# Will this change to a Trainium2 kernel pass its check?

The kernel runs 3 model parts in a row (cnx2, whispe, mpt1b) on the 8 cores of one Trainium2 chip. It is written with Tile and Bass and kept as a source tree under src/, which a build step joins into one file. The check builds it, runs it in the instruction-level simulator with the race detector on, and compares the outputs with a reference. The source before the change passes.

## The change

~~~diff
--- a/src/cnx2/conv.py
+++ b/src/cnx2/conv.py
@@ -7,15 +7,15 @@
     k.dve.tensor_scalar(k.t("c_sel")[:ROWS, :], k.t("c_iota")[:ROWS, :], k.t("c_shift")[:ROWS, :], None, EQ)
 def offsets(k):
     k.pool.iota(k.t("c_iota")[:], pattern=[[1, ROWS]], base=0, channel_multiplier=-1, allow_small_or_imprecise_dtypes=True)
-def diagonals(k, taps, taps_b):
-    d, ident = k.t("c_diag"), k.t("ident")
-    by_g = taps_b.rearrange("p (j g) -> p g j", j=TAPS)
+def diagonals(k):
+    d, ident, taps = k.t("c_diag"), k.t("ident"), k.t("c_taps")
+    k.dve.tensor_copy(k.t("c_tapsf")[:], taps[:])
     for g in range(G):
         if g not in (3, 7):
-            k.pool.affine_select(d[:, g, :, :], spread(by_g[:, g, :].unsqueeze(2), [P, TAPS, P]), pattern=[[0, TAPS], [-1, P]], compare_op=EQ, fill=0.0, base=0, channel_multiplier=1)
+            k.pool.affine_select(d[:, g, :, :], spread(taps[:, :, g].unsqueeze(2), [P, TAPS, P]), pattern=[[0, TAPS], [-1, P]], compare_op=EQ, fill=0.0, base=0, channel_multiplier=1)
             continue
         for j in range(TAPS):
-            k.act.activation(d[:, g, j, :], ident[:], COPY, scale=taps[:, j * G + g : j * G + g + 1])
+            k.act.activation(d[:, g, j, :], ident[:], COPY, scale=k.t("c_tapsf")[:, j, g : g + 1])
         if g == 3:
             yield
 def turn(k):
@@ -24,7 +24,7 @@
         ps = k.bank(half, [P, G // 2, ROWS], F32, "turn")
         for i in range(G // 2):
             g = half * (G // 2) + i
-            k.pe.matmul(ps[:, i, :], x[:, g * P : (g + 1) * P], sel[:ROWS, :], start=True, stop=True)
+            k.pe.matmul(ps[:, i, :], x[:, g::8], sel[:ROWS, :], start=True, stop=True)
         (k.act.copy if half else k.dve.tensor_copy)(xT[:, half * 4 : half * 4 + 4, :], ps[:])
 def convolve(k):
     xT, d, halves = k.t("c_xT"), k.t("c_diag"), []
--- a/src/cnx2/grn.py
+++ b/src/cnx2/grn.py
@@ -2,12 +2,14 @@
 from src.cnx2.config import EPS, F, H
 from src.common.state import ADD, AX, F32, MUL, P, POW
 COPY = mybir.ActivationFunctionType.Copy
+def sizes(k, at):
+    ss, size = k.t("c_ss"), k.t("c_g")[:, 0:F]
+    k.dve.tensor_tensor(size[:, at], ss[:, 0, at], ss[:, 1, at], ADD)
+    k.pool.tensor_tensor(size[:, at], size[:, at], k.t("half")[:, at], POW)
 def scale(k, x, grn, fill):
-    ss, g, hid, every = k.t("c_ss"), k.t("c_g"), k.t("c_hid"), k.t("rx_grn")
+    g, hid, every = k.t("c_g"), k.t("c_hid"), k.t("rx_grn")
     size, total, mean, own, share, factor = g[:, 0:F], g[:, 4:5], g[:, 5:6], g[0:1, 6:7], g[:, 8 : 8 + F], g[:, 12 : 12 + F]
-    for at in (slice(0, 3), slice(3, 4)):
-        k.dve.tensor_tensor(size[:, at], ss[:, 0, at], ss[:, 1, at], ADD)
-        k.pool.tensor_tensor(size[:, at], size[:, at], k.t("half")[:, at], POW)
+    sizes(k, slice(2, 4))
     k.dve.reduce_sum(total, size, AX)
     ps = k.bank(0, [P, 16], F32, "grn")
     k.pe.matmul(ps[0:1, 0:1], total, k.t("ones_f")[:, 0:1], start=True, stop=True)
--- a/src/cnx2/plan.py
+++ b/src/cnx2/plan.py
@@ -4,11 +4,11 @@
 from src.cnx2.config import C, F, G, HALO, HID, OWN, ROWS, T, TAPS
 from src.common import columns, rows
 from src.common.state import BF, F32, P, spread, whole
-TAP_VECTORS = ("cnx2_taps0",)
-VECTORS = ("cnx2_g_a0", "cnx2_b_a0", "cnx2_b_up0", "cnx2_grn0")
+WIDTHS = (G, G, F, F)
 def plan(p):
-    columns.plan(p, "ct", TAPS * G, "conv")
-    columns.plan(p, "cv", 2 * G + 2 * F, "grn")
+    p.add("c_taps", [P, TAPS, G], BF, "start", "conv")
+    p.add("c_tapsf", [P, TAPS, G], F32, "start", "conv")
+    columns.plan(p, "cv", WIDTHS, "grn")
     p.add("c_x", [ROWS, C], BF, "start", "conv")
     p.add("c_shift", [P, 1], F32, "start", "conv")
     p.add("c_iota", [P, ROWS], F32, "start", "conv")
@@ -29,7 +29,7 @@
     p.add("c_hid", [P, F, T], BF, "up", "tail")
     p.add("c_junk", [P, 384], BF, "up", "up")
     p.add("c_ss", [P, 2, F], F32, "up", "grn")
-    p.add("c_g", [P, 24], F32, "grn", "grn")
+    p.add("c_g", [P, 24], F32, "up", "grn")
     p.add("c_part", [P, 2, 4, 512], BF, "down", "norm1")
     p.add("c_partt", [P, 2, 2, 512], BF, "tail", "attn")
     p.add("c_y0", [P, C], BF, "norm1", "scores")
@@ -43,18 +43,19 @@
         whole(k, "c_shift", spread(table[bass.ds(k.pid, 1), :], [P, 1])),
     ]
 def up_loads(k):
-    return [whole(k, "c_wup", k.ins["cnx2_w_up0"][:, :].rearrange("(g p) f -> p g f", p=P))]
+    return [whole(k, "c_wup", k.ins["cnx2_w_up0"][:, :].rearrange("(p g) f -> p g f", p=P))]
 def scale_loads(k):
     return [
         whole(k, "c_ls", spread(k.ins["cnx2_ls0"][:].unsqueeze(0), [P, C])),
         whole(k, "c_lrow", k.ins["cnx2_b_down0"][:].unsqueeze(0)),
     ]
 def down_loads(k):
-    return [whole(k, "c_wdn", k.ins["cnx2_w_down0"][:, :].rearrange("(f p) c -> p f c", p=P))]
+    return [whole(k, "c_wdn", k.ins["cnx2_w_down0"][:, :].rearrange("(p f) c -> p f c", p=P))]
 def residual_loads(k):
     x, r = k.ins["cnx2_x"], k.t("c_xr")
     return [[(r, r[16 * at : 16 * at + 16, :], x[bass.ds(k.pid * 16 + 128 * i, 16), :]) for at, i in enumerate((4, 5, 4, 5, 0, 1, 2, 3))]]
-def views(k, names):
-    v = [k.ins[n] for n in names]
-    return [x[:].rearrange("(n p) -> n p", p=P) if len(x.shape) == 1 else x[:, :].rearrange("j (g p) -> (j g) p", p=P) for x in v]
+def taps(k):
+    return k.ins["cnx2_taps0"][:, :].rearrange("j (p g) -> p j g", p=P)
+def vectors(k):
+    return [columns.view(k, f"cnx2_{n}") for n in ("g_a0", "b_a0", "b_up0", "grn0")]
 
--- a/src/cnx2/up.py
+++ b/src/cnx2/up.py
@@ -13,7 +13,7 @@
             for f, n, ps in tiles:
                 for i in range(4):
                     g = 4 * chunk + i
-                    last = k.pe.matmul(ps[:], w[:, g, f * P : (f + 1) * P], hT[:, chunk, 4 * n : 4 * n + 4, i, :], start=g == 0, stop=g == 7)
+                    last = k.pe.matmul(ps[:], w[:, g, f::F], hT[:, chunk, 4 * n : 4 * n + 4, i, :], start=g == 0, stop=g == 7)
         if wave:
             meanwhile()
         for f, n, ps in tiles:
--- a/src/common/columns.py
+++ b/src/common/columns.py
@@ -1,28 +1,21 @@
-from src.common.state import BF, F32, P
-def plan(p, name, rows, last):
-    p.add(f"{name}_rows", [rows, P], BF, "start", "tail")
-    p.add(f"{name}_b", [P, rows], BF, "start", last)
-    p.add(f"{name}_f", [P, rows], F32, "start", last)
+from src.common.state import BF, P
+def plan(p, name, widths, last):
+    p.add(name, [P, sum(widths)], BF, "start", last)
 def copies(k, name, vectors):
-    rows, at, out = k.t(f"{name}_rows"), 0, []
+    tile, at, out = k.t(name), 0, []
     for v in vectors:
-        out.append((rows, rows[at : at + v.shape[0], :], v))
-        at += v.shape[0]
+        out.append((tile, tile[:, at : at + v.shape[1]], v))
+        at += v.shape[1]
     return out
 def load(k, name, vectors, engine):
     for _, out, src in copies(k, name, vectors):
         engine.dma_start(out, src)
-def turn(k, name, vectors, bank):
-    rows = k.t(f"{name}_rows")
-    total = sum(v.shape[0] for v in vectors)
-    ps = k.bank(bank, [P, total], BF, f"{name}_ps")
-    k.pe.transpose(ps[:], rows[:total, :], k.t("ident")[:total, :total])
-    wide, narrow = k.t(f"{name}_f"), k.t(f"{name}_b")
-    k.dve.tensor_copy(narrow[:, :total], ps[:])
-    k.dve.tensor_copy(wide[:, :total], ps[:])
-    spans, at = [], 0
-    for v in vectors:
-        spans.append(slice(at, at + v.shape[0]))
-        at += v.shape[0]
-    return [wide[:, s] for s in spans], [narrow[:, s] for s in spans]
+def parts(k, name, widths):
+    tile, at, out = k.t(name), 0, []
+    for n in widths:
+        out.append(tile[:, at : at + n])
+        at += n
+    return out
+def view(k, name):
+    return k.ins[name][:].rearrange("(p n) -> p n", p=P)
 
--- a/src/common/exchange.py
+++ b/src/common/exchange.py
@@ -1,7 +1,7 @@
 from src.common import deliver
 from src.common.state import BF, F32, P
 GROUPS = [list(range(8))]
-COUNT = 24
+COUNT = 23
 def plan(p):
     p.add("rx_a", [P, 6144], BF, "start", "end")
     p.add("rx_b", [P, 4096], BF, "start", "end")
@@ -10,10 +10,11 @@
     p.add("rx_y0", [P, 1024], BF, "start", "end")
     p.add("rx_mix", [P, 8, P], BF, "start", "end")
     p.add("rx_crit", [P, 512], BF, "start", "end")
-    p.add("rx_n3", [P, 8, 2, 64], BF, "start", "end")
+    p.add("rx_n3", [P, 8, 64], BF, "start", "end")
+    p.add("rx_y1", [P, 8, 64], BF, "start", "end")
     p.add("rx_mix3", [P, 8, P], BF, "start", "end")
     p.add("rx_y2", [64, 8, 256], BF, "start", "end")
-BUFFERS = ("rx_a", "rx_b", "rx_c", "rx_grn", "rx_y0", "rx_mix", "rx_crit", "rx_n3", "rx_mix3", "rx_y2")
+BUFFERS = ("rx_a", "rx_b", "rx_c", "rx_grn", "rx_y0", "rx_mix", "rx_crit", "rx_n3", "rx_y1", "rx_mix3", "rx_y2")
 class Exchange:
     def __init__(self, k):
         self.k, self.used = k, 0
--- a/src/common/gains.py
+++ b/src/common/gains.py
@@ -4,7 +4,7 @@
     ps = k.bank(bank, [P, n], F32, "gains")
     for f in range(n):
         for g in range(w.shape[1]):
-            k.pe.matmul(ps[:, f : f + 1], w[:, g, f * P : (f + 1) * P], shift[:, g : g + 1], start=g == 0, stop=g == w.shape[1] - 1)
+            k.pe.matmul(ps[:, f : f + 1], w[:, g, f::n], shift[:, g : g + 1], start=g == 0, stop=g == w.shape[1] - 1)
     k.dve.tensor_tensor(out, ps[:], own, ADD)
 def scale(k, w, gain):
     return [lambda g=g: k.dve.tensor_scalar(w[:, g, :], w[:, g, :], gain[:, g : g + 1], None, MUL) for g in range(w.shape[1])]
--- a/src/common/rows.py
+++ b/src/common/rows.py
@@ -18,14 +18,14 @@
     k.act.activation(n[at, 512:1024], halves[1], IDENTITY, bias=shift, scale=rstd)
     k.dve.tensor_scalar(n[at, 0:512], halves[0], mean, rstd, SUB, MUL)
     return n[at, :]
-def turn(k, rows, at, banks, outs):
+def turn(k, rows, at, banks, outs, runs=False):
     n = rows.shape[0]
     ident = k.t("ident")[at, at]
     for i, bank in enumerate(banks):
         ps = k.bank(bank, [P, 4, n], BF, "turn")
         for j in range(4):
             g = 4 * i + j
-            k.pe.transpose(ps[:, j, :], rows[:, g * P : (g + 1) * P], ident)
+            k.pe.transpose(ps[:, j, :], rows[:, g * P : (g + 1) * P] if runs else rows[:, g::8], ident)
         for out, cols in outs:
             (k.act.copy if i else k.dve.tensor_copy)(out[:, 4 * i : 4 * i + 4, :], ps[:, :, cols])
 
--- a/src/common/stream.py
+++ b/src/common/stream.py
@@ -1,6 +1,6 @@
 from concourse import mybir
 SYNC = mybir.DependencyInfo(mybir.DependencyClass.Sync, mybir.DependencyReason.DATA)
-RING = 32
+RING = 12
 PER_COPY = 16
 class Stream:
     def __init__(self, k):
--- a/src/mpt1b/plan.py
+++ b/src/mpt1b/plan.py
@@ -1,18 +1,17 @@
 from src.common import columns
 from src.common.state import BF, F32, P, whole
 from src.mpt1b.config import B, CHUNKS, COLS, E, G, HPC, PAIRS, PAST, RUN
-VECTORS = ("mpt1b_g_a",)
-ROWS = 2 * G
+WIDTHS = (G, G)
 def plan(p):
-    p.add("m_wraw", [P, 2 * G, 3, COLS], BF, "grn", "turn")
-    p.add("m_w", [P, G, 3, COLS], BF, "turn", "qkv3")
-    p.add("m_wtmp", [P, 3, COLS], F32, "turn", "turn")
+    p.add("m_wraw", [P, 2, G, 3, COLS], BF, "attn", "crit")
+    p.add("m_w", [P, G, 3, COLS], BF, "oproj", "qkv3")
+    p.add("m_wtmp", [P, 3, COLS], F32, "oproj", "crit")
     p.add("m_wo", [P, 2 * G, COLS], BF, "oproj", "oproj3")
-    turned = (("start", "norm0", "norm0"), ("up", "grn", "norm1"), ("up", "norm1", "turn"), ("grn", "turn", "turn"))
+    turned = (("start", "norm0", "norm0"), ("up", "grn", "grn"), ("up", "tail", "norm1"), ("down", "turn", "turn"))
     for i, (loaded, begin, end) in enumerate(turned):
         p.add(f"m_k{i}", [P, CHUNKS // 4, RUN, E], BF, loaded, end)
         p.add(f"m_kT{i}", [E, PAIRS // 4, PAST], BF, begin, "scores")
-        p.add(f"m_v{i}", [P, PAIRS // 4, E], BF, "attn" if i < 3 else "oproj", "mix")
+        p.add(f"m_v{i}", [P, PAIRS // 4, E], BF, "oproj" if i < 2 else "norm3", "mix")
     p.add("m_slope", [PAIRS, 1], BF, "start", "norm1")
     p.add("m_nslope", [PAIRS, 1], F32, "start", "norm1")
     p.add("m_alibi", [PAIRS, PAST + 1], F32, "start", "scores")
@@ -35,12 +34,12 @@
     return [whole(k, f"m_k{i}", past[i]) for i in quarters]
 def weight_loads(k):
     w = k.t("m_wraw")
-    return [[(w, w[:, :, i, :], k.ins[f"mpt1b_w_{n}"][:, :].rearrange("(g p) f -> p g f", p=P)) for i, n in enumerate("qkv")]]
+    return [[(w, w[:, :, :, i, :], k.ins[f"mpt1b_w_{n}"][:, :].rearrange("(s p g) f -> p s g f", p=P, s=2)) for i, n in enumerate("qkv")]]
 def value_loads(k, quarters):
     past = k.ins["mpt1b_v_past"]
     return [whole(k, f"m_v{i}", past[i * B // 4 : (i + 1) * B // 4, :, :, :].rearrange("b h s e -> s (b h) e")) for i in quarters]
 def project_loads(k):
     return [whole(k, "m_wo", k.ins["mpt1b_w_o"][:, :].rearrange("(g p) f -> p g f", p=P))]
-def views(k):
-    return [k.ins[v][:].rearrange("(n p) -> n p", p=P) for v in VECTORS]
+def vectors(k):
+    return [k.ins["mpt1b_g_a"][s * 1024 : s * 1024 + 1024].rearrange("(p n) -> p n", p=P) for s in range(2)]
 
--- a/src/mpt1b/qkv.py
+++ b/src/mpt1b/qkv.py
@@ -1,24 +1,24 @@
 from concourse import bass
 from src.common.state import ADD, BF, F32, MUL, P
 from src.mpt1b.config import B, E, G, HPC, SCALE
-def joins(k, gain):
+def joins(k, top, bottom):
     raw, w, tmp = k.t("m_wraw"), k.t("m_w"), k.t("m_wtmp")
     def step(g):
-        k.dve.tensor_scalar(tmp[:], raw[:, g, :, :], gain[:, g : g + 1], None, MUL)
-        k.dve.scalar_tensor_tensor(w[:, g, :, :], raw[:, G + g, :, :], gain[:, G + g : G + g + 1], tmp[:], MUL, ADD)
-    return [lambda *engine, g=g: step(g) for g in range(G)]
+        k.dve.tensor_scalar(tmp[:], raw[:, 0, g, :, :], top[:, g : g + 1], None, MUL)
+        k.dve.scalar_tensor_tensor(w[:, g, :, :], raw[:, 1, g, :, :], bottom[:, g : g + 1], tmp[:], MUL, ADD)
+    return [lambda g=g: step(g) for g in range(G)]
 def qkv(k, n3, bank):
     ps = k.bank(bank, [E, 3 * HPC, B], F32, "qkv")
     for i in range(3):
         for hd in range(HPC):
             for g in range(G):
-                k.pe.matmul(ps[:, i * HPC + hd, :], k.t("m_w")[:, g, i, hd * E : hd * E + E], n3[:, :, 0, 8 * g : 8 * g + 8], start=g == 0, stop=g == G - 1)
+                k.pe.matmul(ps[:, i * HPC + hd, :], k.t("m_w")[:, g, i, hd * E : hd * E + E], n3[:, :, 8 * g : 8 * g + 8], start=g == 0, stop=g == G - 1)
     q, kk, v = (ps[:, i * HPC : i * HPC + HPC, :] for i in range(3))
     k.act.mul(k.t("m_qT")[:], q, SCALE)
     k.dve.tensor_scalar(k.t("m_qs")[:], q, SCALE, None, MUL)
     k.dve.tensor_tensor(k.t("m_qk")[:].rearrange("p b h -> p h b"), k.t("m_qs")[:], kk, MUL)
     k.act.copy(k.t("m_vT")[:].rearrange("p b h -> p h b"), v)
-def residual(k, n3):
-    own = n3[:, :, 1, bass.ds(k.pid_dve % 4 * 16, 16)].rearrange("p r (g j) -> p r g j", j=8)
+def residual(k, y):
+    own = y[:, :, bass.ds(k.pid_dve % 4 * 16, 16)].rearrange("p r (g j) -> p r g j", j=8)
     k.dve.tensor_copy(k.t("m_y1")[:].rearrange("p g (r j) -> p r g j", j=8), own)
 
--- a/src/schedule.py
+++ b/src/schedule.py
@@ -24,7 +24,7 @@
     cplan.plan(p)
     wplan.plan(p)
     mplan.plan(p)
-    columns.plan(p, "wm", wplan.ROWS + mplan.ROWS, "crit")
+    columns.plan(p, "wm", wplan.WIDTHS + mplan.WIDTHS, "crit")
     return p
 def run(tc, ins, outs):
     plan = plan_all()
@@ -32,10 +32,10 @@
     with tc.sbuf_pool(name="arena", bufs=1) as sbuf, tc.psum_pool(name="banks", bufs=1) as psum:
         k = Ctx(tc, ins, outs, Arena(plan, sbuf, psum))
         with exchange.Exchange(k) as x, tc.manual_schedule():
-            c_grn, wv = front(k, x)
             keys = kcache.turns(k, (4, 5))
-            y0 = first_layer(k, x, c_grn, keys)
-            second_layer(k, x, y0, columns.turn(k, "wm", wv, 4), keys)
+            front(k, x)
+            y0 = first_layer(k, x, keys)
+            second_layer(k, x, y0, keys)
             last_part(k, x)
 def pieces(t, c, n):
     return t[:, : c * 32 * n].rearrange("p (c r g t) -> p c r g t", c=c, r=8, g=4)
@@ -46,19 +46,17 @@
     for i, step in enumerate(steps):
         step("dve" if i % 2 else "act")
 def front(k, x):
-    taps_v, cv, wv = cplan.views(k, cplan.TAP_VECTORS), cplan.views(k, cplan.VECTORS), wplan.views(k) + mplan.views(k)
-    columns.load(k, "ct", taps_v, k.act)
+    k.act.dma_start(k.t("c_taps")[:], cplan.taps(k))
     k.pid = k.sp.partition_id()
     k.stream.window("front", cplan.front_loads(k) + cplan.up_loads(k) + mplan.key_loads(k, (0,)))
     consts.make(k)
     conv.offsets(k)
-    consts.warm(k, 8, 6)
-    columns.load(k, "cv", cv, k.act)
+    consts.warm(k, 14, 6)
+    columns.load(k, "cv", cplan.vectors(k), k.act)
     kcache.slopes(k, k.act)
-    small = consts.loads(k) + cplan.residual_loads(k) + cplan.scale_loads(k) + [columns.copies(k, "wm", wv)]
-    k.stream.window("small", small)
-    (taps,), (taps_b,) = columns.turn(k, "ct", taps_v, 7)
-    diagonals = conv.diagonals(k, taps, taps_b)
+    vectors = wplan.vectors(k) + mplan.vectors(k)
+    k.stream.window("small", consts.loads(k) + cplan.residual_loads(k) + cplan.scale_loads(k) + [columns.copies(k, "wm", vectors)])
+    diagonals = conv.diagonals(k)
     next(diagonals)
     conv.selection(k)
     conv.turn(k)
@@ -66,40 +64,39 @@
     consts.make_rest(k)
     halves = conv.convolve(k)
     n = rows.normalize(k, "c_n", halves, slice(0, 96), 1e-6)
-    rows.turn(k, n, slice(0, 96), (4, 5), [(k.t("c_h"), slice(0, 96))])
+    rows.turn(k, n, slice(0, 96), (4, 5), [(k.t("c_h"), slice(0, 96))], runs=True)
     gather_groups(k, x, pieces(k.t("rx_a"), 2, 96), k.t("c_h"))
-    (c_ga, _, c_bup, c_grn), (_, c_ba, _, _) = columns.turn(k, "cv", cv, 7)
+    c_ga, c_ba, c_bup, _ = columns.parts(k, "cv", cplan.WIDTHS)
     gains.bias(k, k.t("c_bup")[:], k.t("c_wup"), c_ba, c_bup, 6)
     for step in gains.scale(k, k.t("c_wup"), c_ga):
         step()
     consts.table(k, GELU)
-    return c_grn, wv
-def first_layer(k, x, c_grn, keys):
+def first_layer(k, x, keys):
     alternate(keys[:8])
-    consts.warm(k, 12, 6)
     def window(after):
         loads = cplan.down_loads(k) + mplan.key_loads(k, (1, 2)) + wplan.attention_loads(k)
         k.stream.window("up", loads, after)
-    last = up.up(k, pieces(k.t("rx_a"), 2, 96), window, lambda: finish.bias_rows(k))
+    def between():
+        finish.bias_rows(k)
+        grn.sizes(k, slice(0, 2))
+    up.up(k, pieces(k.t("rx_a"), 2, 96), window, between)
     consts.table(k, EXP)
-    k.stream.window("grn", mplan.key_loads(k, (3,)) + mplan.weight_loads(k), last)
     def meanwhile():
-        for step in keys[8:14]:
+        for step in keys[8:16]:
             step("act")
         for step in down.fold_scale(k):
             step()
-    grn.scale(k, x, c_grn, meanwhile)
+    grn.scale(k, x, columns.parts(k, "cv", cplan.WIDTHS)[3], meanwhile)
     part, recv = k.t("c_part"), k.t("rx_b")[:].rearrange("p (h i c) -> p h i c", h=2, i=4)
-    y0 = finish.begin(k, slice(64, 128), (6, 7))
     for half in range(2):
         for i in range(4):
-            down.down(k, part, half, i, i, i)
+            first = down.down(k, part, half, i, i, i)
+            if half == i == 0:
+                k.stream.window("down", mplan.key_loads(k, (3,)), first)
         x.scatter_rows(recv[:, half, :, :].rearrange("p i c -> p (i c)"), part[:, half, :, :].rearrange("p i c -> p (i c)"))
-    return y0
-def second_layer(k, x, y0, vectors, keys):
-    wide, narrow = vectors
-    g_a, _, g_m, _, b_q, b_k, b_v, b_up, m_g = wide
-    b_a, b_m = narrow[1], narrow[3]
+    return finish.begin(k, slice(64, 128), (6, 7))
+def second_layer(k, x, y0, keys):
+    g_a, b_a, g_m, b_m, _, _, _, b_up, top, bottom = columns.parts(k, "wm", wplan.WIDTHS + mplan.WIDTHS)
     partt, recvt = k.t("c_partt"), k.t("rx_c")[:, :2048].rearrange("p (h i c) -> p h i c", h=2, i=2)
     for half in range(2):
         for i in range(2):
@@ -107,13 +104,14 @@
     consts.cast(k)
     kcache.alibi(k)
     k.pid_dve = k.dve.partition_id()
-    qkv.bias(k, b_a, k.t("wm_f")[:, 32:35], 4)
+    qkv.bias(k, b_a, k.t("wm")[:, 32:35], 4)
     for step in gains.scale(k, k.t("w_wqkv")[:].rearrange("p g n e -> p g (n e)"), g_a):
         step()
+    alternate(keys[16:22])
     recv = k.t("rx_b")[:].rearrange("p (h i c) -> p h i c", h=2, i=4)
     for half in range(2):
         finish.sums(k, y0, half, recv[:, half, :, :])
-    n = rows.normalize(k, "w_n1", y0, OWN, 1e-5, lambda: keys[14]("act"))
+    n = rows.normalize(k, "w_n1", y0, OWN, 1e-5, lambda: alternate(keys[22:24]))
     rows.turn(k, n, OWN, (0, 1), [(k.t("w_h1"), LOW)])
     h1T = pieces(k.t("rx_a"), 2, 64)
     gather_groups(k, x, h1T, k.t("w_h1"))
@@ -121,54 +119,65 @@
         k.act.copy(k.t("c_y0")[OWN, 512 * half : 512 * half + 512], ps)
     x.scatter_rows(recvt.rearrange("p h i c -> p (h i c)"), partt[:].rearrange("p h i c -> p (h i c)"))
     x.gather_rows(k.t("rx_y0")[:], k.t("c_y0")[64:80, :])
-    joins = mqkv.joins(k, m_g)
-    for i, step in enumerate(keys[15:]):
-        step("act")
-        if i < len(joins):
-            joins[i]()
+    for i, step in enumerate(keys[24:]):
+        step("dve" if i % 3 else "act")
     last = qkv.project(k, h1T)
-    k.stream.window("attn", wplan.project_loads(k) + wplan.forward_loads(k) + mplan.value_loads(k, (0, 1, 2)), last)
+    k.stream.window("attn", wplan.project_loads(k) + wplan.forward_loads(k) + mplan.weight_loads(k), last)
     qkv.finish(k)
     qkv.turn_v(k, 5)
-    yt = finish.begin(k, slice(0, 32), (2, 3))
-    for half in range(2):
-        finish.sums(k, yt, half, recvt[:, half, :, :])
-        k.act.copy(k.t("c_yt")[64:96, 512 * half : 512 * half + 512], yt[half])
     attn.attend(k)
     x.scatter(k.t("rx_mix")[:], k.t("w_mix")[:].rearrange("p s a t -> p s (a t)"))
     k.pool.tensor_copy(k.t("c_y0")[LOW, :], k.t("rx_y0")[LOW, :])
     consts.table(k, GELU)
     gains.bias(k, k.t("w_bup")[:], k.t("w_wup"), b_m, b_up, 7)
     x2 = oproj.begin(k, (0, 1))
+    yt = finish.begin(k, slice(0, 32), (2, 3))
+    for half in range(2):
+        finish.sums(k, yt, half, recvt[:, half, :, :])
+        k.act.copy(k.t("c_yt")[64:96, 512 * half : 512 * half + 512], yt[half])
     for step in gains.scale(k, k.t("w_wup"), g_m):
         step()
+    joins = mqkv.joins(k, top, bottom)
+    for step in joins[:2]:
+        step()
+    consts.warm(k, 6, 7)
     first = oproj.project(k, x2, k.t("rx_mix"))
-    k.stream.window("oproj", mplan.value_loads(k, (3,)) + mplan.project_loads(k), first)
+    k.stream.window("oproj", mplan.value_loads(k, (0, 1)), first)
+    joins[2]()
     n = rows.normalize(k, "w_n2", x2, slice(0, 128), 1e-5)
     rows.turn(k, n, slice(0, 128), (4, 5), [(k.t("w_h2c"), LOW), (k.t("w_h2o"), OWN)])
     ffn.up_crit(k, (2, 3))
     oproj.keep(k, x2)
+    joins[3]()
+    joins[4]()
     ffn.down_crit(k, 6)
     x.scatter_tokens(k.t("rx_crit")[:], k.t("w_partc")[:])
     gather_groups(k, x, pieces(k.t("rx_b"), 2, 64), k.t("w_h2o"))
+    joins[5]()
     y1c = wfinish.begin(k, (0, 1), 0, 8, k.t("pick_b")[:])
     wfinish.crit_sums(k, y1c, k.t("rx_crit")[:])
     n = rows.normalize(k, "w_n3", y1c, slice(0, 8), 1e-5)
     n3T = k.t("w_n3T")
     rows.turn(k, n, slice(0, 8), (4, 5), [(n3T[:, 0, :, :], slice(0, 8))])
+    x.gather(k.t("rx_n3")[:], n3T[:, 0, :, :].rearrange("p g j -> p (g j)"))
     k.act.copy(k.t("w_y1c")[:, 0:512], y1c[0])
     k.dve.tensor_copy(k.t("w_y1c")[:, 512:1024], y1c[1])
-    rows.turn(k, k.t("w_y1c")[:], slice(0, 8), (6, 7), [(n3T[:, 1, :, :], slice(0, 8))])
-    x.gather(k.t("rx_n3")[:].rearrange("p r a t -> p r (a t)"), n3T[:].rearrange("p a g j -> p (a g j)"))
+    rows.turn(k, k.t("w_y1c")[:], slice(0, 8), (6, 7), [(n3T[:, 1, :, :], slice(0, 8))], runs=True)
+    x.gather(k.t("rx_y1")[:], n3T[:, 1, :, :].rearrange("p g j -> p (g j)"))
+    for step in joins[6:]:
+        step()
 def last_part(k, x):
     h2T, part = pieces(k.t("rx_b"), 2, 64), k.t("w_part")
     recv = k.t("rx_c")[:].rearrange("p (h i c) -> p h i c", h=2, i=4)
-    for f in range(4):
-        ffn.up(k, f, h2T, 2 + f % 2)
-    consts.table(k, EXP)
+    for f in range(3):
+        first = ffn.up(k, f, h2T, 2 + f % 2)
+        if f == 0:
+            k.stream.window("ffn", mplan.value_loads(k, (2, 3)) + mplan.project_loads(k), first)
     n3 = k.t("rx_n3")
     mqkv.qkv(k, n3, 6)
-    mqkv.residual(k, n3)
+    ffn.up(k, 3, h2T, 3)
+    consts.table(k, EXP)
+    mqkv.residual(k, k.t("rx_y1"))
     deliver.rows(k, x, k.t("tx_0")[:], k.t("c_y0"), 4, k.outs[0][:512, :])
     deliver.rows(k, x, k.t("tx_1")[:], k.t("c_yt"), 2, k.outs[0][512:, :])
     scores.scores(k, 4, 5)
@@ -186,11 +195,12 @@
     send(1)
     moproj.project(k, ps, k.t("rx_mix3"))
     x.gather(k.t("rx_y2")[:], k.t("m_own")[:])
-    k.sp.dma_start(k.outs[2][:, :], k.t("rx_y2")[:].rearrange("b r c -> b (r c)"))
     y1 = wfinish.begin(k, (4, 5), 64, 64, k.t("ident_f")[:, 64:])
     for half in range(2):
         finish.sums(k, y1, half, recv[:, half, :, :])
         at = slice(512 * half, 512 * half + 512)
         (k.dve.tensor_copy if half else k.act.copy)(k.t("w_y1")[OWN, at], y1[half])
+        if half:
+            k.sp.dma_start(k.outs[2][:, :], k.t("rx_y2")[:].rearrange("b r c -> b (r c)"))
         deliver.rows(k, x, k.t("rx_a")[:, :4096].rearrange("p (i c) -> p i c", i=4), k.t("w_y1"), 4, k.outs[1][:, :], at)
 
--- a/src/whispe/ffn.py
+++ b/src/whispe/ffn.py
@@ -7,7 +7,7 @@
     for f in range(F):
         ps = k.bank(banks[f % 2], [P, 64], F32, "upc")
         for g in range(G):
-            k.pe.matmul(ps[:], w[:, g, f * P : (f + 1) * P], h[:, g, :], start=g == 0, stop=g == G - 1)
+            k.pe.matmul(ps[:], w[:, g, f::F], h[:, g, :], start=g == 0, stop=g == G - 1)
         k.act.activation(hid[:, f, :], ps[:], GELU, bias=k.t("w_bup")[:, f : f + 1])
 def down_crit(k, bank):
     w, hid = k.t("w_wdn"), k.t("w_hidc")
@@ -20,7 +20,7 @@
     ps = k.bank(bank, [P, T], F32, "up")
     for g in range(G):
         rhs = h2T[:, g // 4, :, g % 4, :].rearrange("p r (i q) -> p i r q", q=16)
-        last = k.pe.matmul(ps[:], k.t("w_wup")[:, g, f * P : (f + 1) * P], rhs, start=g == 0, stop=g == G - 1)
+        last = k.pe.matmul(ps[:], k.t("w_wup")[:, g, f::F], rhs, start=g == 0, stop=g == G - 1)
     k.act.activation(k.t("w_hid")[:, f, :], ps[:], GELU, bias=k.t("w_bup")[:, f : f + 1])
     return last
 def down(k, half, i, bank, copy):
--- a/src/whispe/plan.py
+++ b/src/whispe/plan.py
@@ -1,8 +1,7 @@
 from src.common import columns, rows
 from src.common.state import BF, F32, P, whole
 from src.whispe.config import C, F, G, HID, HPC, OWN, R, T
-VECTORS = ("whispe_g_a", "whispe_b_a", "whispe_g_m", "whispe_b_m", "whispe_b_q", "whispe_b_k", "whispe_b_v", "whispe_b_up")
-ROWS = 4 * G + 3 + F
+WIDTHS = (G, G, G, G, 1, 1, 1, F)
 def plan(p):
     p.add("w_wqkv", [P, G, 3, P], BF, "up", "qkv")
     p.add("w_wo", [P, 8, C], BF, "qkv", "oproj")
@@ -36,7 +35,7 @@
     p.add("w_y1", [P, C], BF, "end", "end")
 def attention_loads(k):
     w = k.t("w_wqkv")
-    return [[(w, w[:, :, i, :], k.ins[f"whispe_w_{n}"][:, :].rearrange("(g p) f -> p g f", p=P)) for i, n in enumerate("qkv")]]
+    return [[(w, w[:, :, i, :], k.ins[f"whispe_w_{n}"][:, :].rearrange("(p g) f -> p g f", p=P)) for i, n in enumerate("qkv")]]
 def project_loads(k):
     return [
         whole(k, "w_wo", k.ins["whispe_w_o"][:, :].rearrange("(r p) c -> p r c", p=P)),
@@ -45,9 +44,9 @@
     ]
 def forward_loads(k):
     return [
-        whole(k, "w_wup", k.ins["whispe_w_up"][:, :].rearrange("(g p) f -> p g f", p=P)),
-        whole(k, "w_wdn", k.ins["whispe_w_down"][:, :].rearrange("(f p) c -> p f c", p=P)),
+        whole(k, "w_wup", k.ins["whispe_w_up"][:, :].rearrange("(p g) f -> p g f", p=P)),
+        whole(k, "w_wdn", k.ins["whispe_w_down"][:, :].rearrange("(p f) c -> p f c", p=P)),
     ]
-def views(k):
-    return [k.ins[v][:].rearrange("(n p) -> n p", p=P) for v in VECTORS]
+def vectors(k):
+    return [columns.view(k, f"whispe_{n}") for n in ("g_a", "b_a", "g_m", "b_m", "b_q", "b_k", "b_v", "b_up")]
 
~~~

## Review

The diff rewrites plan lifetimes such as c_g from "up" and m_wraw from "attn" to "crit", and the calls in src/schedule.py. What is the order of phases, and which calls stand around the changed windows in src/schedule.py?

~~~text
$ cat -n src/schedule.py | sed -n '1,80p'
1	from concourse import mybir
2	from src.cnx2 import conv, down, finish, grn, up
3	from src.cnx2 import plan as cplan
4	from src.common import columns, consts, deliver, exchange, gains, rows
5	from src.common.arena import Arena, Plan
6	from src.common.state import Ctx
7	from src.mpt1b import kcache, mix, scores
8	from src.mpt1b import oproj as moproj
9	from src.mpt1b import plan as mplan
10	from src.mpt1b import qkv as mqkv
11	from src.whispe import attn, ffn, oproj, qkv
12	from src.whispe import finish as wfinish
13	from src.whispe import plan as wplan
14	STAGES = (
15	    "start conv norm0 up grn down tail norm1 turn qkv attn oproj norm2 crit norm3 ffn qkv3 scores softmax mix oproj3 end"
16	).split()
17	OWN, LOW = slice(64, 128), slice(0, 64)
18	EXP, GELU = mybir.ActivationFunctionType.Exp, mybir.ActivationFunctionType.Gelu_apprx_tanh
19	def plan_all():
20	    p = Plan(STAGES)
21	    consts.plan(p)
22	    exchange.plan(p)
23	    deliver.plan(p)
24	    cplan.plan(p)
25	    wplan.plan(p)
26	    mplan.plan(p)
27	    columns.plan(p, "wm", wplan.ROWS + mplan.ROWS, "crit")
28	    return p
29	def run(tc, ins, outs):
30	    plan = plan_all()
31	    print("SBUF bytes a partition:", plan.place())
32	    with tc.sbuf_pool(name="arena", bufs=1) as sbuf, tc.psum_pool(name="banks", bufs=1) as psum:
33	        k = Ctx(tc, ins, outs, Arena(plan, sbuf, psum))
34	        with exchange.Exchange(k) as x, tc.manual_schedule():
35	            c_grn, wv = front(k, x)
36	            keys = kcache.turns(k, (4, 5))
37	            y0 = first_layer(k, x, c_grn, keys)
38	            second_layer(k, x, y0, columns.turn(k, "wm", wv, 4), keys)
39	            last_part(k, x)
40	def pieces(t, c, n):
41	    return t[:, : c * 32 * n].rearrange("p (c r g t) -> p c r g t", c=c, r=8, g=4)
42	def gather_groups(k, x, out, own):
43	    for c in range(2):
44	        x.gather(out[:, c, :, :, :].rearrange("p r g t -> p r (g t)"), own[:, 4 * c : 4 * c + 4, :].rearrange("p g t -> p (g t)"))
45	def alternate(steps):
46	    for i, step in enumerate(steps):
47	        step("dve" if i % 2 else "act")
48	def front(k, x):
49	    taps_v, cv, wv = cplan.views(k, cplan.TAP_VECTORS), cplan.views(k, cplan.VECTORS), wplan.views(k) + mplan.views(k)
50	    columns.load(k, "ct", taps_v, k.act)
51	    k.pid = k.sp.partition_id()
52	    k.stream.window("front", cplan.front_loads(k) + cplan.up_loads(k) + mplan.key_loads(k, (0,)))
53	    consts.make(k)
54	    conv.offsets(k)
55	    consts.warm(k, 8, 6)
56	    columns.load(k, "cv", cv, k.act)
57	    kcache.slopes(k, k.act)
58	    small = consts.loads(k) + cplan.residual_loads(k) + cplan.scale_loads(k) + [columns.copies(k, "wm", wv)]
59	    k.stream.window("small", small)
60	    (taps,), (taps_b,) = columns.turn(k, "ct", taps_v, 7)
61	    diagonals = conv.diagonals(k, taps, taps_b)
62	    next(diagonals)
63	    conv.selection(k)
64	    conv.turn(k)
65	    next(diagonals, None)
66	    consts.make_rest(k)
67	    halves = conv.convolve(k)
68	    n = rows.normalize(k, "c_n", halves, slice(0, 96), 1e-6)
69	    rows.turn(k, n, slice(0, 96), (4, 5), [(k.t("c_h"), slice(0, 96))])
70	    gather_groups(k, x, pieces(k.t("rx_a"), 2, 96), k.t("c_h"))
71	    (c_ga, _, c_bup, c_grn), (_, c_ba, _, _) = columns.turn(k, "cv", cv, 7)
72	    gains.bias(k, k.t("c_bup")[:], k.t("c_wup"), c_ba, c_bup, 6)
73	    for step in gains.scale(k, k.t("c_wup"), c_ga):
74	        step()
75	    consts.table(k, GELU)
76	    return c_grn, wv
77	def first_layer(k, x, c_grn, keys):
78	    alternate(keys[:8])
79	    consts.warm(k, 12, 6)
80	    def window(after):
~~~

The stages stand in lines 14-16: crit precedes norm3, and the diff runs joins[6:] after the w_n3 steps while m_wraw, m_wtmp and wm end at crit. From the Arena import in line 5: how does the arena place tiles, and what orders two tiles that share bytes?

~~~text
$ cat -n src/common/arena.py | sed -n '1,80p'
1	from concourse import mybir
2	SBUF_BYTES = 207 * 1024
3	BANK = 2048
4	SIZE = {mybir.dt.bfloat16: 2, mybir.dt.float32: 4}
5	class Spec:
6	    def __init__(self, name, shape, dtype, first, last):
7	        self.name, self.shape, self.dtype, self.first, self.last = name, list(shape), dtype, first, last
8	        n = SIZE[dtype]
9	        for d in shape[1:]:
10	            n *= d
11	        self.bytes = -(-n // 32) * 32
12	        self.offset = None
13	    def meets(self, other):
14	        return self.first <= other.last and other.first <= self.last
15	class Plan:
16	    def __init__(self, stages):
17	        self.order = {s: i for i, s in enumerate(stages)}
18	        self.specs = {}
19	    def add(self, name, shape, dtype, first, last):
20	        assert name not in self.specs, name
21	        self.specs[name] = Spec(name, shape, dtype, self.order[first], self.order[last])
22	    def _first_fit(self, order):
23	        done = []
24	        for s in order:
25	            at = 0
26	            for o in sorted((o for o in done if o.meets(s)), key=lambda o: o.offset):
27	                if at + s.bytes <= o.offset:
28	                    break
29	                at = max(at, o.offset + o.bytes)
30	            s.offset = at
31	            done.append(s)
32	        return max(s.offset + s.bytes for s in done)
33	    def place(self):
34	        specs = list(self.specs.values())
35	        keys = (
36	            lambda s: (-(s.last - s.first) * s.bytes, s.name),
37	            lambda s: (-s.bytes, s.first - s.last, s.name),
38	            lambda s: (s.first - s.last, -s.bytes, s.name),
39	            lambda s: (-(s.bytes // 4096), s.first - s.last, s.name),
40	            lambda s: (s.first, -s.last, -s.bytes, s.name),
41	            lambda s: (-s.last, s.first, -s.bytes, s.name),
42	        )
43	        best = min(range(len(keys)), key=lambda i: self._first_fit(sorted(specs, key=keys[i])))
44	        top = self._first_fit(sorted(specs, key=keys[best]))
45	        assert top <= SBUF_BYTES, f"the plan needs {top} bytes of each partition"
46	        return top
47	class Arena:
48	    def __init__(self, plan, sbuf, psum):
49	        self.plan, self.sbuf, self.psum, self.made = plan, sbuf, psum, {}
50	    def get(self, name):
51	        if name not in self.made:
52	            s = self.plan.specs[name]
53	            self.made[name] = self.sbuf.tile(s.shape, s.dtype, name=name, offset=s.offset)
54	        return self.made[name]
55	    def bank(self, first, shape, dtype=mybir.dt.float32, name="ps"):
56	        return self.psum.tile(list(shape), dtype, name=f"{name}_b{first}", offset=first * BANK)
~~~

The arena places tiles by stage spans in lines 13-32 and passes each offset to sbuf.tile in line 53; what orders tiles with shared bytes is not shown there and stays open. From the diff hunk in src/whispe/plan.py: which spans do the w_ tiles have, above all those beginning at norm3 or ffn?

~~~text
$ cat -n src/whispe/plan.py | sed -n '1,53p'
1	from src.common import columns, rows
2	from src.common.state import BF, F32, P, whole
3	from src.whispe.config import C, F, G, HID, HPC, OWN, R, T
4	VECTORS = ("whispe_g_a", "whispe_b_a", "whispe_g_m", "whispe_b_m", "whispe_b_q", "whispe_b_k", "whispe_b_v", "whispe_b_up")
5	ROWS = 4 * G + 3 + F
6	def plan(p):
7	    p.add("w_wqkv", [P, G, 3, P], BF, "up", "qkv")
8	    p.add("w_wo", [P, 8, C], BF, "qkv", "oproj")
9	    p.add("w_wup", [P, G, HID], BF, "qkv", "ffn")
10	    p.add("w_wdn", [P, F, C], BF, "qkv", "mix")
11	    p.add("w_bqkv", [P, 3], F32, "start", "qkv")
12	    p.add("w_bup", [P, F], F32, "start", "ffn")
13	    p.add("w_bo", [1, C], BF, "qkv", "oproj")
14	    p.add("w_bd", [1, C], BF, "qkv", "end")
15	    rows.plan(p, "w_n1", "norm1", "norm1")
16	    p.add("w_h1", [P, G, OWN], BF, "norm1", "qkv")
17	    for n in "qkv":
18	        p.add(f"w_{n}T", [P, T], BF, "qkv", "attn")
19	    p.add("w_v", [P, R, P], BF, "qkv", "attn")
20	    p.add("w_m", [P, 3, HPC * R], F32, "attn", "attn")
21	    p.add("w_p", [P, R, HPC, T], BF, "attn", "attn")
22	    p.add("w_pT", [P, R, HPC, R, P], BF, "attn", "attn")
23	    p.add("w_rows", [P, R, P], BF, "attn", "attn")
24	    p.add("w_mix", [P, 8, 2, OWN], BF, "attn", "oproj")
25	    p.add("w_x2", [P, C], F32, "oproj", "end")
26	    rows.plan(p, "w_n2", "norm2", "norm2")
27	    p.add("w_h2c", [P, G, OWN], BF, "norm2", "crit")
28	    p.add("w_h2o", [P, G, OWN], BF, "norm2", "ffn")
29	    p.add("w_hidc", [P, F, OWN], BF, "crit", "crit")
30	    p.add("w_partc", [P, 512], BF, "crit", "norm3")
31	    p.add("w_y1c", [8, C], BF, "norm3", "end")
32	    rows.plan(p, "w_n3", "norm3", "norm3")
33	    p.add("w_n3T", [P, 2, G, 8], BF, "norm3", "qkv3")
34	    p.add("w_hid", [P, F, T], BF, "ffn", "mix")
35	    p.add("w_part", [P, 2, 4, 512], BF, "scores", "end")
36	    p.add("w_y1", [P, C], BF, "end", "end")
37	def attention_loads(k):
38	    w = k.t("w_wqkv")
39	    return [[(w, w[:, :, i, :], k.ins[f"whispe_w_{n}"][:, :].rearrange("(g p) f -> p g f", p=P)) for i, n in enumerate("qkv")]]
40	def project_loads(k):
41	    return [
42	        whole(k, "w_wo", k.ins["whispe_w_o"][:, :].rearrange("(r p) c -> p r c", p=P)),
43	        whole(k, "w_bo", k.ins["whispe_b_o"][:].unsqueeze(0)),
44	        whole(k, "w_bd", k.ins["whispe_b_down"][:].unsqueeze(0)),
45	    ]
46	def forward_loads(k):
47	    return [
48	        whole(k, "w_wup", k.ins["whispe_w_up"][:, :].rearrange("(g p) f -> p g f", p=P)),
49	        whole(k, "w_wdn", k.ins["whispe_w_down"][:, :].rearrange("(f p) c -> p f c", p=P)),
50	    ]
51	def views(k):
52	    return [k.ins[v][:].rearrange("(n p) -> n p", p=P) for v in VECTORS]
~~~

Around the second layer, in which order do the windows, joins, first uses of tiles and stage bodies stand?

~~~text
$ cat -n src/schedule.py | sed -n '80,159p'
80	    def window(after):
81	        loads = cplan.down_loads(k) + mplan.key_loads(k, (1, 2)) + wplan.attention_loads(k)
82	        k.stream.window("up", loads, after)
83	    last = up.up(k, pieces(k.t("rx_a"), 2, 96), window, lambda: finish.bias_rows(k))
84	    consts.table(k, EXP)
85	    k.stream.window("grn", mplan.key_loads(k, (3,)) + mplan.weight_loads(k), last)
86	    def meanwhile():
87	        for step in keys[8:14]:
88	            step("act")
89	        for step in down.fold_scale(k):
90	            step()
91	    grn.scale(k, x, c_grn, meanwhile)
92	    part, recv = k.t("c_part"), k.t("rx_b")[:].rearrange("p (h i c) -> p h i c", h=2, i=4)
93	    y0 = finish.begin(k, slice(64, 128), (6, 7))
94	    for half in range(2):
95	        for i in range(4):
96	            down.down(k, part, half, i, i, i)
97	        x.scatter_rows(recv[:, half, :, :].rearrange("p i c -> p (i c)"), part[:, half, :, :].rearrange("p i c -> p (i c)"))
98	    return y0
99	def second_layer(k, x, y0, vectors, keys):
100	    wide, narrow = vectors
101	    g_a, _, g_m, _, b_q, b_k, b_v, b_up, m_g = wide
102	    b_a, b_m = narrow[1], narrow[3]
103	    partt, recvt = k.t("c_partt"), k.t("rx_c")[:, :2048].rearrange("p (h i c) -> p h i c", h=2, i=2)
104	    for half in range(2):
105	        for i in range(2):
106	            down.down(k, partt, half, i, 4 + i, 2 * half + i)
107	    consts.cast(k)
108	    kcache.alibi(k)
109	    k.pid_dve = k.dve.partition_id()
110	    qkv.bias(k, b_a, k.t("wm_f")[:, 32:35], 4)
111	    for step in gains.scale(k, k.t("w_wqkv")[:].rearrange("p g n e -> p g (n e)"), g_a):
112	        step()
113	    recv = k.t("rx_b")[:].rearrange("p (h i c) -> p h i c", h=2, i=4)
114	    for half in range(2):
115	        finish.sums(k, y0, half, recv[:, half, :, :])
116	    n = rows.normalize(k, "w_n1", y0, OWN, 1e-5, lambda: keys[14]("act"))
117	    rows.turn(k, n, OWN, (0, 1), [(k.t("w_h1"), LOW)])
118	    h1T = pieces(k.t("rx_a"), 2, 64)
119	    gather_groups(k, x, h1T, k.t("w_h1"))
120	    for half, ps in enumerate(y0):
121	        k.act.copy(k.t("c_y0")[OWN, 512 * half : 512 * half + 512], ps)
122	    x.scatter_rows(recvt.rearrange("p h i c -> p (h i c)"), partt[:].rearrange("p h i c -> p (h i c)"))
123	    x.gather_rows(k.t("rx_y0")[:], k.t("c_y0")[64:80, :])
124	    joins = mqkv.joins(k, m_g)
125	    for i, step in enumerate(keys[15:]):
126	        step("act")
127	        if i < len(joins):
128	            joins[i]()
129	    last = qkv.project(k, h1T)
130	    k.stream.window("attn", wplan.project_loads(k) + wplan.forward_loads(k) + mplan.value_loads(k, (0, 1, 2)), last)
131	    qkv.finish(k)
132	    qkv.turn_v(k, 5)
133	    yt = finish.begin(k, slice(0, 32), (2, 3))
134	    for half in range(2):
135	        finish.sums(k, yt, half, recvt[:, half, :, :])
136	        k.act.copy(k.t("c_yt")[64:96, 512 * half : 512 * half + 512], yt[half])
137	    attn.attend(k)
138	    x.scatter(k.t("rx_mix")[:], k.t("w_mix")[:].rearrange("p s a t -> p s (a t)"))
139	    k.pool.tensor_copy(k.t("c_y0")[LOW, :], k.t("rx_y0")[LOW, :])
140	    consts.table(k, GELU)
141	    gains.bias(k, k.t("w_bup")[:], k.t("w_wup"), b_m, b_up, 7)
142	    x2 = oproj.begin(k, (0, 1))
143	    for step in gains.scale(k, k.t("w_wup"), g_m):
144	        step()
145	    first = oproj.project(k, x2, k.t("rx_mix"))
146	    k.stream.window("oproj", mplan.value_loads(k, (3,)) + mplan.project_loads(k), first)
147	    n = rows.normalize(k, "w_n2", x2, slice(0, 128), 1e-5)
148	    rows.turn(k, n, slice(0, 128), (4, 5), [(k.t("w_h2c"), LOW), (k.t("w_h2o"), OWN)])
149	    ffn.up_crit(k, (2, 3))
150	    oproj.keep(k, x2)
151	    ffn.down_crit(k, 6)
152	    x.scatter_tokens(k.t("rx_crit")[:], k.t("w_partc")[:])
153	    gather_groups(k, x, pieces(k.t("rx_b"), 2, 64), k.t("w_h2o"))
154	    y1c = wfinish.begin(k, (0, 1), 0, 8, k.t("pick_b")[:])
155	    wfinish.crit_sums(k, y1c, k.t("rx_crit")[:])
156	    n = rows.normalize(k, "w_n3", y1c, slice(0, 8), 1e-5)
157	    n3T = k.t("w_n3T")
158	    rows.turn(k, n, slice(0, 8), (4, 5), [(n3T[:, 0, :, :], slice(0, 8))])
159	    k.act.copy(k.t("w_y1c")[:, 0:512], y1c[0])
~~~

The question on memory needs the whole plan. From the p.add calls in the diff: which tiles does src/mpt1b declare, with which sizes and first and last stages?

~~~text
$ grep -rnE 'p\.add\(' src/mpt1b
src/mpt1b/plan.py:7:    p.add("m_wraw", [P, 2 * G, 3, COLS], BF, "grn", "turn")
src/mpt1b/plan.py:8:    p.add("m_w", [P, G, 3, COLS], BF, "turn", "qkv3")
src/mpt1b/plan.py:9:    p.add("m_wtmp", [P, 3, COLS], F32, "turn", "turn")
src/mpt1b/plan.py:10:    p.add("m_wo", [P, 2 * G, COLS], BF, "oproj", "oproj3")
src/mpt1b/plan.py:13:        p.add(f"m_k{i}", [P, CHUNKS // 4, RUN, E], BF, loaded, end)
src/mpt1b/plan.py:14:        p.add(f"m_kT{i}", [E, PAIRS // 4, PAST], BF, begin, "scores")
src/mpt1b/plan.py:15:        p.add(f"m_v{i}", [P, PAIRS // 4, E], BF, "attn" if i < 3 else "oproj", "mix")
src/mpt1b/plan.py:16:    p.add("m_slope", [PAIRS, 1], BF, "start", "norm1")
src/mpt1b/plan.py:17:    p.add("m_nslope", [PAIRS, 1], F32, "start", "norm1")
src/mpt1b/plan.py:18:    p.add("m_alibi", [PAIRS, PAST + 1], F32, "start", "scores")
src/mpt1b/plan.py:19:    p.add("m_y1", [P, 2, B], BF, "qkv3", "oproj3")
src/mpt1b/plan.py:20:    p.add("m_qs", [E, HPC, B], F32, "qkv3", "scores")
src/mpt1b/plan.py:21:    p.add("m_qT", [E, HPC, B], BF, "qkv3", "scores")
src/mpt1b/plan.py:22:    p.add("m_qk", [E, B, HPC], F32, "qkv3", "scores")
src/mpt1b/plan.py:23:    p.add("m_vT", [E, B, HPC], F32, "qkv3", "mix")
src/mpt1b/plan.py:24:    p.add("m_sT", [P, PAIRS], F32, "scores", "scores")
src/mpt1b/plan.py:25:    p.add("m_s", [PAIRS, PAST + 1], F32, "scores", "softmax")
src/mpt1b/plan.py:26:    p.add("m_st", [PAIRS, 4], F32, "scores", "mix")
src/mpt1b/plan.py:27:    p.add("m_p", [PAIRS, PAST], BF, "scores", "mix")
src/mpt1b/plan.py:28:    p.add("m_pT", [PAST, PAIRS], BF, "scores", "mix")
src/mpt1b/plan.py:29:    p.add("m_dg", [PAIRS, PAIRS], F32, "scores", "mix")
src/mpt1b/plan.py:30:    p.add("m_new", [E, PAIRS], F32, "mix", "mix")
src/mpt1b/plan.py:31:    p.add("m_mix", [E, HPC, B], BF, "mix", "oproj3")
src/mpt1b/plan.py:32:    p.add("m_own", [B, COLS], BF, "oproj3", "end")
~~~

The earlier listing of src/whispe/plan.py shows w_y1c, w_n3 and w_n3T beginning at norm3 in lines 31-33, while joins[6:] would read tiles ending at crit after them. Hazards: those shared bytes, the moved m_wraw and value loads, RING 12 counts, COUNT 23 semaphores. From the offset argument in src/common/arena.py line 53: how does Tile treat overlapping tiles?

~~~text
$ grep -rnE 'offset: (Optional|int)|overlap|released? .*(tile|slot)|manual_schedule' docs
(library or docs, not printed)
~~~

The answer lies in docs/trainium-docs/programming-models/02-tile.md line 48: hand-placed tiles may overlap, and Tile adds waits at the first write of the new tile. From that line: what becomes of an old tile that is used again after a newer tile on its bytes was written?

~~~text
$ cat -n docs/trainium-docs/programming-models/02-tile.md | sed -n '46,58p'
(library or docs, not printed)
~~~

In short, the rule for tiles placed by offset is this: the first write to a tile is held back until any tile that was written before it and shares bytes with it has been used for the last time. From that, a last use that stands behind this write on the same engine's queue would make a cycle. That makes placement decisive. From the plan calls in src/schedule.py lines 21-23: which tiles and sizes do consts, exchange and deliver add?

~~~text
$ grep -rnE 'p\.add\(|^def plan|^    for .* in .*:$|^[A-Z, ]+ = [^m]' src/common
src/common/arena.py:3:BANK = 2048
src/common/arena.py:4:SIZE = {mybir.dt.bfloat16: 2, mybir.dt.float32: 4}
src/common/gains.py:5:    for f in range(n):
src/common/stream.py:3:RING = 32
src/common/rows.py:4:def plan(p, name, first, last):
src/common/rows.py:5:    p.add(f"{name}_st", [P, 16], F32, first, last)
src/common/rows.py:6:    p.add(f"{name}_n", [P, 1024], BF, first, last)
src/common/rows.py:10:    for i, h in enumerate(halves):
src/common/rows.py:24:    for i, bank in enumerate(banks):
src/common/state.py:5:ADD, SUB, MUL, MAX, POW = (getattr(mybir.AluOpType, x) for x in ("add", "subtract", "mult", "max", "pow"))
src/common/state.py:7:CORES = 8
src/common/state.py:8:P = 128
src/common/consts.py:5:def plan(p):
src/common/consts.py:6:    p.add("ident", [P, P], BF, "start", "end")
src/common/consts.py:7:    p.add("ident_f", [P, P], F32, "start", "end")
src/common/consts.py:8:    p.add("ones_f", [P, P], F32, "start", "end")
src/common/consts.py:9:    p.add("ones_b", [1, P], BF, "start", "end")
src/common/consts.py:10:    p.add("idle", [P, 512], BF, "start", "end")
src/common/consts.py:11:    p.add("half", [P, 4], F32, "start", "grn")
src/common/consts.py:12:    p.add("minus_half", [P, 1], F32, "start", "end")
src/common/consts.py:13:    p.add("pick_f", [P, 272], F32, "start", "norm1")
src/common/consts.py:14:    p.add("pick_q", [P, 4, 64], BF, "start", "end")
src/common/consts.py:15:    p.add("spare", [P, 1], F32, "start", "end")
src/common/consts.py:16:    p.add("pick_h", [P, 2, 8], BF, "start", "end")
src/common/consts.py:17:    p.add("pick_b", [P, 8], F32, "start", "end")
src/common/consts.py:32:    for _ in range(n):
src/common/consts.py:36:    for i in range(4):
src/common/consts.py:39:    for a in range(2):
src/common/consts.py:42:    for r in range(8):
src/common/columns.py:2:def plan(p, name, rows, last):
src/common/columns.py:3:    p.add(f"{name}_rows", [rows, P], BF, "start", "tail")
src/common/columns.py:4:    p.add(f"{name}_b", [P, rows], BF, "start", last)
src/common/columns.py:5:    p.add(f"{name}_f", [P, rows], F32, "start", last)
src/common/columns.py:8:    for v in vectors:
src/common/columns.py:13:    for _, out, src in copies(k, name, vectors):
src/common/columns.py:24:    for v in vectors:
src/common/fold.py:3:    for i, (lhsT, rhs) in enumerate(terms):
src/common/fold.py:7:    for i in range(n):
src/common/exchange.py:3:GROUPS = [list(range(8))]
src/common/exchange.py:4:COUNT = 24
(58 lines in all)
~~~

From the cplan.plan call in src/schedule.py line 24: which tiles does src/cnx2/plan.py add, with which shapes and spans?

~~~text
$ cat -n src/cnx2/plan.py | sed -n '1,46p'
1	import numpy as np
2	from concourse import bass
3	from concourse.expressions_rust import smax, smin
4	from src.cnx2.config import C, F, G, HALO, HID, OWN, ROWS, T, TAPS
5	from src.common import columns, rows
6	from src.common.state import BF, F32, P, spread, whole
7	TAP_VECTORS = ("cnx2_taps0",)
8	VECTORS = ("cnx2_g_a0", "cnx2_b_a0", "cnx2_b_up0", "cnx2_grn0")
9	def plan(p):
10	    columns.plan(p, "ct", TAPS * G, "conv")
11	    columns.plan(p, "cv", 2 * G + 2 * F, "grn")
12	    p.add("c_x", [ROWS, C], BF, "start", "conv")
13	    p.add("c_shift", [P, 1], F32, "start", "conv")
14	    p.add("c_iota", [P, ROWS], F32, "start", "conv")
15	    p.add("c_sel", [P, ROWS], BF, "start", "conv")
16	    p.add("c_xT", [P, G, ROWS], BF, "conv", "conv")
17	    p.add("c_diag", [P, G, TAPS, P], BF, "start", "conv")
18	    rows.plan(p, "c_n", "conv", "norm0")
19	    p.add("c_h", [P, G, OWN], BF, "norm0", "up")
20	    p.add("c_wup", [P, G, HID], BF, "start", "up")
21	    p.add("c_bup", [P, F], F32, "start", "up")
22	    p.add("c_wdn", [P, F, C], BF, "start", "tail")
23	    p.add("c_ls", [P, C], BF, "start", "grn")
24	    p.add("c_lrow", [1, C], BF, "start", "grn")
25	    p.add("c_brow", [1, C], F32, "up", "grn")
26	    p.add("c_bhi", [1, C], BF, "up", "attn")
27	    p.add("c_blo", [1, C], BF, "up", "attn")
28	    p.add("c_xr", [P, C], BF, "start", "attn")
29	    p.add("c_hid", [P, F, T], BF, "up", "tail")
30	    p.add("c_junk", [P, 384], BF, "up", "up")
31	    p.add("c_ss", [P, 2, F], F32, "up", "grn")
32	    p.add("c_g", [P, 24], F32, "grn", "grn")
33	    p.add("c_part", [P, 2, 4, 512], BF, "down", "norm1")
34	    p.add("c_partt", [P, 2, 2, 512], BF, "tail", "attn")
35	    p.add("c_y0", [P, C], BF, "norm1", "scores")
36	    p.add("c_yt", [P, C], BF, "attn", "scores")
37	def front_loads(k):
38	    first = smin(smax(k.pid * OWN - HALO, 0), T - ROWS)
39	    shift = np.array([[3.0]] + [[0.0]] * 6 + [[-3.0]], np.float32)
40	    table = k.nc.inline_tensor(shift, name="cnx2_shift")
41	    return [
42	        whole(k, "c_x", k.ins["cnx2_x"][bass.ds(first, ROWS), :]),
43	        whole(k, "c_shift", spread(table[bass.ds(k.pid, 1), :], [P, 1])),
44	    ]
45	def up_loads(k):
46	    return [whole(k, "c_wup", k.ins["cnx2_w_up0"][:, :].rearrange("(g p) f -> p g f", p=P))]
~~~

The shapes in the plans use names such as COLS, PAIRS, PAST, RUN, HID and T from the config files. From the import lines of src/mpt1b/plan.py and src/whispe/plan.py: which values do they hold?

~~~text
$ grep -rnE '^[A-Z][A-Z_, ]* = .*[0-9A-Z]' src
src/mpt1b/config.py:1:B, C, HEADS, E, PAST = 64, 2048, 16, 128, 128
src/mpt1b/config.py:2:G = C // 256
src/mpt1b/config.py:3:HPC = HEADS // 8
src/mpt1b/config.py:4:PAIRS = B * HPC
src/mpt1b/config.py:5:COLS = C // 8
src/mpt1b/config.py:6:EPS = 1e-5
src/mpt1b/config.py:7:SCALE = 0.088388348
src/mpt1b/config.py:8:RUN = 4
src/mpt1b/config.py:9:CHUNKS = PAIRS // RUN
src/mpt1b/plan.py:4:VECTORS = ("mpt1b_g_a",)
src/mpt1b/plan.py:5:ROWS = 2 * G
src/mpt1b/scores.py:4:EXP = mybir.ActivationFunctionType.Exp
src/cnx2/grn.py:4:COPY = mybir.ActivationFunctionType.Copy
src/cnx2/config.py:1:T, C, H, TAPS = 768, 1024, 4096, 7
src/cnx2/config.py:2:G = C // 128
src/cnx2/config.py:3:OWN = T // 8
src/cnx2/config.py:4:HALO = TAPS // 2
src/cnx2/config.py:5:ROWS = OWN + 2 * HALO
src/cnx2/config.py:6:HID = H // 8
src/cnx2/config.py:7:F = HID // 128
src/cnx2/config.py:8:HEAD_TILES, TAIL_TILES = 4, 2
src/cnx2/config.py:9:EPS = 1e-6
src/cnx2/plan.py:7:TAP_VECTORS = ("cnx2_taps0",)
src/cnx2/plan.py:8:VECTORS = ("cnx2_g_a0", "cnx2_b_a0", "cnx2_b_up0", "cnx2_grn0")
src/cnx2/conv.py:4:EQ = mybir.AluOpType.is_equal
src/cnx2/conv.py:5:COPY = mybir.ActivationFunctionType.Copy
src/cnx2/up.py:4:GELU = mybir.ActivationFunctionType.Gelu_apprx_tanh
src/cnx2/up.py:5:N = 4 * OWN
src/schedule.py:17:OWN, LOW = slice(64, 128), slice(0, 64)
src/schedule.py:18:EXP, GELU = mybir.ActivationFunctionType.Exp, mybir.ActivationFunctionType.Gelu_apprx_tanh
src/common/arena.py:2:SBUF_BYTES = 207 * 1024
src/common/arena.py:3:BANK = 2048
src/common/arena.py:4:SIZE = {mybir.dt.bfloat16: 2, mybir.dt.float32: 4}
src/common/stream.py:2:SYNC = mybir.DependencyInfo(mybir.DependencyClass.Sync, mybir.DependencyReason.DATA)
src/common/stream.py:3:RING = 32
src/common/stream.py:4:PER_COPY = 16
src/common/rows.py:3:IDENTITY = mybir.ActivationFunctionType.Identity
src/common/state.py:3:BF = mybir.dt.bfloat16
src/common/state.py:5:ADD, SUB, MUL, MAX, POW = (getattr(mybir.AluOpType, x) for x in ("add", "subtract", "mult", "max", "pow"))
src/common/state.py:6:AX = mybir.AxisListType.X
(67 lines in all)
~~~

The shapes and spans make m_wraw 2*8*3*256*2 = 24576 bytes, ending at crit, so w_n3_n beginning at norm3 likely falls inside it. The diff also passes bfloat16 columns as scalars to tensor_scalar. From that: do the libraries demand float32 for such a scalar?

~~~text
$ grep -rnE 'scalar.*(must be|must have|requires|needs).*(float32|fp32|f32|dtype)|(float32|fp32).*scalar[12]? .*(must|assert|required)' lib/concourse
(library or docs, not printed)
~~~

From the normalize call on w_n3 in src/schedule.py line 156: which engines first write w_n3_n and w_n3_st, and hence which queue would wait for the late joins?

~~~text
$ cat -n src/common/rows.py | sed -n '1,31p'
1	from concourse import mybir
2	from src.common.state import ADD, BF, F32, MUL, P, POW, SUB
3	IDENTITY = mybir.ActivationFunctionType.Identity
4	def plan(p, name, first, last):
5	    p.add(f"{name}_st", [P, 16], F32, first, last)
6	    p.add(f"{name}_n", [P, 1024], BF, first, last)
7	def normalize(k, name, halves, at, eps, fill=None):
8	    st, n = k.t(f"{name}_st"), k.t(f"{name}_n")
9	    stats, mean, var, rstd, shift = st[at, 0:12], st[at, 12:13], st[at, 13:14], st[at, 14:15], st[at, 15:16]
10	    for i, h in enumerate(halves):
11	        k.dve.bn_stats(stats[:, 6 * i : 6 * i + 6], h)
12	    if fill:
13	        fill()
14	    k.dve.bn_aggr(st[at, 12:14], stats.rearrange("p (c s) -> p c s", s=6))
15	    k.dve.tensor_scalar(var, var, eps, None, ADD)
16	    k.pool.tensor_tensor(rstd, var, k.t("minus_half")[at, :], POW)
17	    k.dve.scalar_tensor_tensor(shift, mean, -1.0, rstd, MUL, MUL)
18	    k.act.activation(n[at, 512:1024], halves[1], IDENTITY, bias=shift, scale=rstd)
19	    k.dve.tensor_scalar(n[at, 0:512], halves[0], mean, rstd, SUB, MUL)
20	    return n[at, :]
21	def turn(k, rows, at, banks, outs):
22	    n = rows.shape[0]
23	    ident = k.t("ident")[at, at]
24	    for i, bank in enumerate(banks):
25	        ps = k.bank(bank, [P, 4, n], BF, "turn")
26	        for j in range(4):
27	            g = 4 * i + j
28	            k.pe.transpose(ps[:, j, :], rows[:, g * P : (g + 1) * P], ident)
29	        for out, cols in outs:
30	            (k.act.copy if i else k.dve.tensor_copy)(out[:, 4 * i : 4 * i + 4, :], ps[:, :, cols])
~~~

The grep over lib/concourse named one integer rule in bass.py line 1259; it did not settle whether a bfloat16 scalar is allowed. src/common/rows.py lines 11-19 showed that k.dve starts w_n3_st and both k.act and k.dve write w_n3_n. What does the check make of joins that outlive their declared stage?

## Verdict

1. The change ends m_wraw and m_wtmp at crit, but runs joins[6:] after the w_n3 work in second_layer. Before it, every join ran at turn, which was those tiles' last stage.
2. src/common/arena.py lines 13-32 let spans that do not meet share bytes. w_n3_st, w_n3_n, w_n3T and w_y1c begin at norm3, straight after crit. m_wraw takes 2*8*3*256*2 = 24576 bytes. Some of these tiles likely fall on bytes of m_wraw; neither the offsets nor the winning sort key were established.
3. The Tile page, line 48, makes a first write wait for the last use of older tiles on those bytes. src/common/rows.py line 19 writes w_n3_n on k.dve, line 18 on k.act. joins[6:] read m_wraw on k.dve later in manual order. The write waits for a read standing behind it: a cycle. This weighs most.
4. m_v2 and m_v3 load only after the joins in written order, so they close no cycle by themselves.
5. Permutations: the (p g) loads, g::8 turns, f::F slices and runs=True agree on the printed lines.
6. Open: RING 12 and its wait counts, COUNT 23, PSUM banks, and bfloat16 scalars; none was read through. They weigh less than the cycle.

Forecast: deadlock.

## The check

~~~text
tile_stack_cnx2_whispe_mpt1b.py: 33 modules, 1115 lines
E   concourse.bass_interp.DeadlockException: Deadlock detected!
E   Tile m_v2_1374 (needed by I-2498, InstRemoteWaitInc from src/common/stream.py:11) is waiting for a slot of tag 'offset=94208 bytes=8192 bufs=1 align_bytes=32' of pool 'arena' (bufs=1); live tiles on the bytes of that tag's free slots: m_wraw_928.
E   Tile w_n3_st_1316 (needed by I-1318, InstBNStats from src/common/rows.py:11) is waiting for a slot of tag 'offset=112896 bytes=64 bufs=1 align_bytes=32' of pool 'arena' (bufs=1); live tiles on the bytes of that tag's free slots: m_wraw_928.
E   If tiles on the same bytes must be live at the same time, give one of them other bytes, for example with offset= or a larger ring window.
Core 0 deadlocked waiting for tile slot m_v2_1374 (space=SB, bytes=1048576, tag=Some("offset=94208 bytes=8192 bufs=1 align_bytes=32_arena_95")) in I-2498
Core 0 deadlocked waiting for tile slot w_n3_st_1316 (space=SB, bytes=8192, tag=Some("offset=112896 bytes=64 bufs=1 align_bytes=32_arena_95")) in I-1318
(cores stuck: [0]; every core's waits and its program are in check.log)
1 failed
~~~

## Finding the cause

The check names m_wraw as the live tile under both w_n3_st at offset 112896 and m_v2 at offset 94208, so the placement hazard fired. From those names: which plan lines in the changed src end a tile at crit, and which of them serve the joins?

~~~text
$ grep -rnE '"crit"\)|joins|"norm3"' src
src/mpt1b/plan.py:6:    p.add("m_wraw", [P, 2, G, 3, COLS], BF, "attn", "crit")
src/mpt1b/plan.py:8:    p.add("m_wtmp", [P, 3, COLS], F32, "oproj", "crit")
src/mpt1b/plan.py:14:        p.add(f"m_v{i}", [P, PAIRS // 4, E], BF, "oproj" if i < 2 else "norm3", "mix")
src/mpt1b/qkv.py:4:def joins(k, top, bottom):
src/schedule.py:27:    columns.plan(p, "wm", wplan.WIDTHS + mplan.WIDTHS, "crit")
src/schedule.py:140:    joins = mqkv.joins(k, top, bottom)
src/schedule.py:141:    for step in joins[:2]:
src/schedule.py:146:    joins[2]()
src/schedule.py:151:    joins[3]()
src/schedule.py:152:    joins[4]()
src/schedule.py:156:    joins[5]()
src/schedule.py:167:    for step in joins[6:]:
src/whispe/plan.py:26:    p.add("w_h2c", [P, G, OWN], BF, "norm2", "crit")
src/whispe/plan.py:28:    p.add("w_hidc", [P, F, OWN], BF, "crit", "crit")
src/whispe/plan.py:29:    p.add("w_partc", [P, 512], BF, "crit", "norm3")
src/whispe/plan.py:30:    p.add("w_y1c", [8, C], BF, "norm3", "end")
src/whispe/plan.py:31:    rows.plan(p, "w_n3", "norm3", "norm3")
src/whispe/plan.py:32:    p.add("w_n3T", [P, 2, G, 8], BF, "norm3", "qkv3")
~~~

The grep showed three tiles that serve the joins and end at crit: m_wraw and m_wtmp in src/mpt1b/plan.py lines 6 and 8, and wm in src/schedule.py line 27. Does the check pass when their spans reach norm3, the stage of joins[6:]?

The message says that w_n3_st (offset 112896) and m_v2 (offset 94208) wait for slots whose bytes m_wraw holds. The change set m_wraw and m_wtmp to end at crit (src/mpt1b/plan.py lines 6 and 8), and wm ends at crit too (src/schedule.py line 27), yet src/schedule.py line 167 runs joins[6:] after the w_n3 normalize and turns, in norm3. The arena therefore laid norm3 tiles on m_wraw. The bn_stats in src/common/rows.py line 11 waits on DVE for m_wraw to be released, and the release needs joins[6:], which stand later on DVE under manual_schedule. That is a cycle. m_v2 is blocked by the same live tile. The late joins, combined with spans ending at crit, set it off.

~~~diff
--- a/src/mpt1b/plan.py
+++ b/src/mpt1b/plan.py
@@ -3,9 +3,9 @@
 from src.mpt1b.config import B, CHUNKS, COLS, E, G, HPC, PAIRS, PAST, RUN
 WIDTHS = (G, G)
 def plan(p):
-    p.add("m_wraw", [P, 2, G, 3, COLS], BF, "attn", "crit")
+    p.add("m_wraw", [P, 2, G, 3, COLS], BF, "attn", "norm3")
     p.add("m_w", [P, G, 3, COLS], BF, "oproj", "qkv3")
-    p.add("m_wtmp", [P, 3, COLS], F32, "oproj", "crit")
+    p.add("m_wtmp", [P, 3, COLS], F32, "oproj", "norm3")
     p.add("m_wo", [P, 2 * G, COLS], BF, "oproj", "oproj3")
     turned = (("start", "norm0", "norm0"), ("up", "grn", "grn"), ("up", "tail", "norm1"), ("down", "turn", "turn"))
     for i, (loaded, begin, end) in enumerate(turned):
--- a/src/schedule.py
+++ b/src/schedule.py
@@ -24,7 +24,7 @@
     cplan.plan(p)
     wplan.plan(p)
     mplan.plan(p)
-    columns.plan(p, "wm", wplan.WIDTHS + mplan.WIDTHS, "crit")
+    columns.plan(p, "wm", wplan.WIDTHS + mplan.WIDTHS, "norm3")
     return p
 def run(tc, ins, outs):
     plan = plan_all()
~~~

The three tiles keep their own bytes until the last join, so the cycle at w_n3_st goes and the kernel likely passes. The risk left is memory: m_wraw now meets m_v2 and m_v3 in norm3, and the plan could exceed 207 KiB.

~~~text
tile_stack_cnx2_whispe_mpt1b.py: 33 modules, 1115 lines
E   ValueError: Unable to balance aps with more than 3 dims for APs m_wraw_928 and mpt1b_w_q with shapes [128, 16, 1, 256] and [128, 2, 8, 256]; aps [[12288, 128], [768, 16], [1, 1], [1, 256]] and [[2048, 128], [262144, 2], [256, 8], [1, 256]]
E     Generated at src/common/stream.py:18
E   ant_traceback:   File "test_sim_stack_cnx2_whispe_mpt1b.py", line 1161, in test_tile_stack_cnx2_whispe_mpt1b
E       _rtest()
E     File "test_sim_stack_cnx2_whispe_mpt1b.py", line 867, in test_tile_stack_cnx2_whispe_mpt1b
E       _ret = tile_stack_cnx2_whispe_mpt1b_kernel(tc, ins, outs)
E     File "src/main.py:10, in tile_stack_cnx2_whispe_mpt1b_kernel
E       schedule__run(tc, ins, outs)
E     File "src/schedule.py:38, in schedule__run
E       schedule__second_layer(k, x, y0, keys)
E     File "src/schedule.py:125, in schedule__second_layer
E       k.stream.window("attn", whispe_plan__project_loads(k) + whispe_plan__forward_loads(k) + mpt1b_plan__weight_loads(k), last)
E     File "src/common/stream.py:18, in window
E       self.k.sp.dma_start(out, src).then_inc(sem, common_stream__PER_COPY)
E   I-936:  SP DMACopy wait:S[PE_88]>=430 wait:S[DMAHOSTGEN2_88]>=32 wait:S[DMAHOSTGEN3_88]>=32 wait:S[stream_0]>=32 wait:S[stream_1]>=64 wait:S[stream_8]>=16 wait:S[stream_10]>=16 wait:S[stream_11]>=16 out=[sym_ap(m_wraw_928)] in=[sym_ap(mpt1b_w_q)] queue=qSPDynamicHW mode=Copy oob_is_err=True cce_op=AluOpType.bypass single_packet=False ant_dge_precooked=False  update:S[stream_8]+=16 layer=timed_kernel
1 failed
~~~

The deadlock is gone, and the build now refuses the m_wraw load: the tile's s and g merge while the source's do not, giving more than three dimensions. Two copies per weight, one for each s, likely fit. From src/common/stream.py line 18: how does the window group and count copies?

~~~text
$ cat -n src/common/stream.py | sed -n '1,30p'
1	from concourse import mybir
2	SYNC = mybir.DependencyInfo(mybir.DependencyClass.Sync, mybir.DependencyReason.DATA)
3	RING = 12
4	PER_COPY = 16
5	class Stream:
6	    def __init__(self, k):
7	        self.k, self.turn = k, 0
8	        self.ring = [k.tc.alloc_semaphore(f"stream_{i}") for i in range(RING)]
9	    def window(self, name, entries, after=None):
10	        done = {}
11	        with self.k.tc.tile_critical(name=f"stream_{name}", done=done) as section:
12	            if after is not None:
13	                self.k.tc.add_manual_dep(section, after.ins.name, SYNC, reason="window of the stream")
14	            for copies in entries:
15	                sem = self.ring[self.turn % RING]
16	                self.turn += 1
17	                for _, out, src in copies:
18	                    self.k.sp.dma_start(out, src).then_inc(sem, PER_COPY)
19	                tiles = list({id(t): t for t, _, _ in copies}.values())
20	                done[(sem, PER_COPY * len(copies))] = tiles
~~~

From the whole() calls in the plans: how does whole() form the groups of copies that the window takes, and what else leans on the stream semaphores or on RING?

~~~text
$ grep -rnE 'RING|PER_COPY|stream|def whole|return \[\(' src
src/schedule.py:51:    k.stream.window("front", cplan.front_loads(k) + cplan.up_loads(k) + mplan.key_loads(k, (0,)))
src/schedule.py:58:    k.stream.window("small", consts.loads(k) + cplan.residual_loads(k) + cplan.scale_loads(k) + [columns.copies(k, "wm", vectors)])
src/schedule.py:78:        k.stream.window("up", loads, after)
src/schedule.py:95:                k.stream.window("down", mplan.key_loads(k, (3,)), first)
src/schedule.py:125:    k.stream.window("attn", wplan.project_loads(k) + wplan.forward_loads(k) + mplan.weight_loads(k), last)
src/schedule.py:145:    k.stream.window("oproj", mplan.value_loads(k, (0, 1)), first)
src/schedule.py:175:            k.stream.window("ffn", mplan.value_loads(k, (2, 3)) + mplan.project_loads(k), first)
src/common/stream.py:3:RING = 12
src/common/stream.py:4:PER_COPY = 16
src/common/stream.py:8:        self.ring = [k.tc.alloc_semaphore(f"stream_{i}") for i in range(RING)]
src/common/stream.py:11:        with self.k.tc.tile_critical(name=f"stream_{name}", done=done) as section:
src/common/stream.py:13:                self.k.tc.add_manual_dep(section, after.ins.name, SYNC, reason="window of the stream")
src/common/stream.py:15:                sem = self.ring[self.turn % RING]
src/common/stream.py:18:                    self.k.sp.dma_start(out, src).then_inc(sem, PER_COPY)
src/common/stream.py:20:                done[(sem, PER_COPY * len(copies))] = tiles
src/common/state.py:2:from src.common.stream import Stream
src/common/state.py:12:        self.stream = Stream(self)
src/common/state.py:18:def whole(k, name, src):
src/common/state.py:20:    return [(t, t[:], src)]
~~~

From the weight_loads hunk in the diff, the exact lines of src/mpt1b/plan.py are needed. How do weight_loads, value_loads and the other loads build their copies?

~~~text
$ cat -n src/mpt1b/plan.py | sed -n '26,46p'
26	    p.add("m_p", [PAIRS, PAST], BF, "scores", "mix")
27	    p.add("m_pT", [PAST, PAIRS], BF, "scores", "mix")
28	    p.add("m_dg", [PAIRS, PAIRS], F32, "scores", "mix")
29	    p.add("m_new", [E, PAIRS], F32, "mix", "mix")
30	    p.add("m_mix", [E, HPC, B], BF, "mix", "oproj3")
31	    p.add("m_own", [B, COLS], BF, "oproj3", "end")
32	def key_loads(k, quarters):
33	    past = k.ins["mpt1b_k_past"][:, :, :, :].flatten().rearrange("(q c p j e) -> q p c j e", q=4, p=P, j=RUN, e=E)
34	    return [whole(k, f"m_k{i}", past[i]) for i in quarters]
35	def weight_loads(k):
36	    w = k.t("m_wraw")
37	    return [[(w, w[:, :, :, i, :], k.ins[f"mpt1b_w_{n}"][:, :].rearrange("(s p g) f -> p s g f", p=P, s=2)) for i, n in enumerate("qkv")]]
38	def value_loads(k, quarters):
39	    past = k.ins["mpt1b_v_past"]
40	    return [whole(k, f"m_v{i}", past[i * B // 4 : (i + 1) * B // 4, :, :, :].rearrange("b h s e -> s (b h) e")) for i in quarters]
41	def project_loads(k):
42	    return [whole(k, "m_wo", k.ins["mpt1b_w_o"][:, :].rearrange("(g p) f -> p g f", p=P))]
43	def vectors(k):
44	    return [k.ins["mpt1b_g_a"][s * 1024 : s * 1024 + 1024].rearrange("(p n) -> p n", p=P) for s in range(2)]
~~~

src/common/stream.py lines 14-20 take one semaphore for each entry and count 16 for each copy in it, so an entry may hold more copies without a new semaphore. Does the kernel pass when weight_loads in src/mpt1b/plan.py loads each weight as two copies, one for each half s?

The build refuses the copy of mpt1b_w_q to m_wraw issued at src/common/stream.py line 18, because its patterns cannot be balanced within three dimensions. src/mpt1b/plan.py line 37, rewritten by the change, splits the source as (s p g): strides 262144 for s and 256 for g, which do not merge. In the tile, fixing one i leaves runs of 256 elements at stride 768, so s and g merge to 16 there but g and f cannot merge. Matching both sides needs partition, s, g and f, which is four dimensions. The old order (g p) had one row index and three dimensions. One copy for each half s leaves partition, g and f. The entry keeps one semaphore and counts 6 * 16 = 96.

~~~diff
--- a/src/mpt1b/plan.py
+++ b/src/mpt1b/plan.py
@@ -34,7 +34,7 @@
     return [whole(k, f"m_k{i}", past[i]) for i in quarters]
 def weight_loads(k):
     w = k.t("m_wraw")
-    return [[(w, w[:, :, :, i, :], k.ins[f"mpt1b_w_{n}"][:, :].rearrange("(s p g) f -> p s g f", p=P, s=2)) for i, n in enumerate("qkv")]]
+    return [[(w, w[:, s, :, i, :], k.ins[f"mpt1b_w_{n}"][s * 1024 : s * 1024 + 1024, :].rearrange("(p g) f -> p g f", p=P)) for i, n in enumerate("qkv") for s in range(2)]]
 def value_loads(k, quarters):
     past = k.ins["mpt1b_v_past"]
     return [whole(k, f"m_v{i}", past[i * B // 4 : (i + 1) * B // 4, :, :, :].rearrange("b h s e -> s (b h) e")) for i in quarters]
~~~

Each m_wraw copy has three dimensions and the build should accept the attn window. The values land where joins reads them, so the kernel likely passes; ring reuse at RING 12 and the COUNT of exchange semaphores are what remain unproven.

~~~text
tile_stack_cnx2_whispe_mpt1b.py: 33 modules, 1115 lines
Relative error of output 0 in the simulator: 2.846e-03
Relative error of output 1 in the simulator: 4.496e-03
Relative error of output 2 in the simulator: 5.552e-03
1 passed
~~~

The fix was run again with one part left out at a time (lines of the changed kernel):
- src/mpt1b/plan.py:6: needed; without it: E   concourse.bass_interp.DeadlockException: Deadlock detected!
- src/mpt1b/plan.py:8: needed; without it: E   concourse.bass_interp.DeadlockException: Deadlock detected!
- src/mpt1b/plan.py:37: needed; without it: E   ValueError: Unable to balance aps with more than 3 dims for APs m_wraw_928 and mpt1b_w_q with shapes [128, 16, 1, 256] and [128, 2, 8, 256]; aps [[12288, 128], [768, 16], [1, 1], [1, 256]] and [[2
- src/schedule.py:27: needed; without it: E   concourse.bass_interp.DeadlockException: Deadlock detected!

## Why

The change ran joins[6:] in src/schedule.py after the w_n3 steps, but m_wraw, m_wtmp and wm were declared to end at crit. The arena placed w_n3_st, which begins at norm3, on bytes of m_wraw. Its first write, bn_stats on DVE (src/common/rows.py line 11), waited for m_wraw, whose last joins stood later on DVE. The build reported the deadlock, naming both tiles. Leaving out any one of the three span extensions brought a deadlock back; those messages do not show which tiles met.

The first try slipped by naming memory as the risk left: the (s p g) copy into m_wraw could not be balanced within three dimensions.

In these runs, the build deadlocked where joins ran past the declared last stage of a tile they used; the version that passed had spans reaching the last join.

Read before the verdict: src/schedule.py:1-80, src/common/arena.py:1-80, src/whispe/plan.py:1-53, src/schedule.py:80-159, docs/trainium-docs/programming-models/02-tile.md:46-58, src/cnx2/plan.py:1-46, src/common/rows.py:1-31.
